# Will this change to a Trainium2 kernel pass its check?

The kernel runs 3 model parts in a row (eva02, sana, gemma270) on the 8 cores of one Trainium2 chip. It is written with Tile and Bass and kept as a source tree under src/, which a build step joins into one file. The check builds it, runs it in the instruction-level simulator with the race detector on, and compares the outputs with a reference. The source before the change passes.

## The change

~~~diff
--- a/src/common/arena.py
+++ b/src/common/arena.py
@@ -7,7 +7,7 @@
     "const": 10624,
     "ring": SLOT_BYTES * SLOTS,
     "early": 34816,
-    "mail": 15616,
+    "mail": 15680,
 }
 REGIONS["work"] = END - BASE - sum(REGIONS.values())
 def region_start(name):
--- a/src/common/exchange.py
+++ b/src/common/exchange.py
@@ -1,5 +1,5 @@
 from concourse.replica_groups import get_cc_xor_peer_info, get_hbm_peer
-from src.common.arena import WIDTH
+from src.common.arena import FP32, WIDTH
 ARMS, CORES = 128, 8
 ENGINES = 8
 def route_to_first(logical):
@@ -32,6 +32,9 @@
         m.nc.gpsimd.remote_dma_broadcast_einops(out, in_, remote_sem=there, local_sem=here, **pattern)
         self.sent[name] = (here, m.nc.gpsimd.remote_dma_broadcast_local_sem_inc, None)
         return (there, 16, None)
+    def hello(self):
+        out = self.box("hello", [128, 8, 2], FP32)
+        return self.spread("hello", out, self.m.const["zero"][:, 0:2], [self.m.const["ones_at"]], repeat="R p c -> S p R c")
     def to_peer(self, name, out, in_, after):
         m, g = self.m, self.m.nc.gpsimd
         there, here = self.semaphores(name)
--- a/src/eva02/attend.py
+++ b/src/eva02/attend.py
@@ -1,4 +1,5 @@
 from concourse import mybir
+from src.common import warm
 from src.eva02 import peaks
 OP = mybir.AluOpType
 ACT = mybir.ActivationFunctionType
@@ -58,10 +59,12 @@
 def run(m, L, cols, after_rows):
     for tile in range(8):
         peaks.find(m, L, 0, tile, 2 * (tile % 3))
+        warm.keep(m, 7, 1)
         if tile == 4:
             peaks.to_row(m, L, 0, 0, 6)
-    peaks.find(m, L, 1, 0, 4, False)
+    peaks.score(m, L, 1, 0, 4)
     peaks.to_row(m, L, 0, 1, 7)
+    peaks.reduce(m, L, 1, 0, 4, False)
     after_rows()
     scores(m, L, 0)
     scores(m, L, 1)
--- a/src/eva02/layer.py
+++ b/src/eva02/layer.py
@@ -15,7 +15,7 @@
         m.dve.mark(m.nc.vector.memset(L.zhT[0 : C.OLD, g, C.HID_KT - 1, :], 0.0))
 def begin(m, L):
     L.rstd_at, L.z_at, L.turned, L.hT_at = {}, {}, {}, {0: [], 1: []}
-    L.raw_at, L.products_at, L.turn_free, L.turns, L.arm_at, L.row_at, L.peak_at, L.mix_at = {}, {}, [None, None], 0, {}, {}, {}, {}
+    L.scored, L.raw_at, L.products_at, L.turn_free, L.turns, L.arm_at, L.row_at, L.peak_at, L.mix_at = {}, {}, {}, [None, None], 0, {}, {}, {}, {}
     L.p_at, L.p_free = [None] * 3, [None] * 3
 def projections(m, L, cols):
     act, dve = m.act, m.dve
--- a/src/eva02/peaks.py
+++ b/src/eva02/peaks.py
@@ -1,20 +1,24 @@
 from concourse import mybir
 OP = mybir.AluOpType
 ROW = (64, 0)
-def find(m, L, h, tile, pair, whole=True):
-    q, k, v = L.arm["q"], L.arm["k"], m.nc.vector
-    done = []
+def score(m, L, h, tile, pair):
+    q, k = L.arm["q"], L.arm["k"]
     for half in range(2):
         m.pe.wait(L.arm_at["q", tile // 4], L.arm_at["k", half])
         m.bank_wait(pair + half)
         rhs = k[:, h, half * 512 : half * 512 + 512]
-        done.append(m.pe.mark(m.nc.tensor.matmul(m.psum.bank(pair + half), q[:, h, tile * 128 : (tile + 1) * 128], rhs, start=True, stop=True)))
+        inst = m.nc.tensor.matmul(m.psum.bank(pair + half), q[:, h, tile * 128 : (tile + 1) * 128], rhs, start=True, stop=True)
+        L.scored[h, tile, half] = m.pe.mark(inst)
+def reduce(m, L, h, tile, pair, whole):
     for half in range(1 if whole else 2):
-        m.dve.wait(done[1] if whole else done[half])
+        m.dve.wait(L.scored[h, tile, 1 if whole else half])
         src = m.psum.banks(pair, 2).rearrange("p a b -> p (a b)") if whole else m.psum.bank(pair + half)
-        mark = m.dve.mark(v.tensor_reduce(L.peak[:, h, tile, half : half + 1], src, mybir.AxisListType.X, OP.max))
+        mark = m.dve.mark(m.nc.vector.tensor_reduce(L.peak[:, h, tile, half : half + 1], src, mybir.AxisListType.X, OP.max))
         m.bank_free(mark, *((pair, pair + 1) if whole else (pair + half,)))
     L.peak_at[h, tile] = mark
+def find(m, L, h, tile, pair, whole=True):
+    score(m, L, h, tile, pair)
+    reduce(m, L, h, tile, pair, whole)
 def to_row(m, L, h, half, bank):
     tiles = range(half * 4, half * 4 + 4)
     four = slice(half * 4, half * 4 + 4)
--- a/src/eva02/project.py
+++ b/src/eva02/project.py
@@ -26,7 +26,7 @@
         L.mo.piece(half, L.x1[:, cols], done)
         warm.keep(m, 7, 4, marks[half], done)
     L.mo.close(C.EPS)
-    warm.keep(m, 7, 4, L.mo.joined)
+    warm.keep(m, 7, 2, L.mo.joined)
 def turn_own(m, L, cols):
     m.act.wait(cols.ready)
     m.dve.wait(cols.ready)
--- a/src/sana/layer.py
+++ b/src/sana/layer.py
@@ -3,16 +3,18 @@
 def run(m, L, cols, rows, meanwhile):
     L.m1.close(C.EPS)
     warm.keep(m, 7, 4)
-    warm.keep(m, 7, 4, L.m1.joined)
+    warm.keep(m, 7, 2, L.m1.joined)
     norm_in.turned(m, L, cols)
     m.dve.mark(m.nc.vector.memset(L.part, 0.0))
     qkv.keys(m, L, rows)
     qkv.values(m, L, rows)
     qkv.state(m, L)
     got = mix.trade(m, L)
-    qkv.queries(m, L, cols)
+    qkv.queries(m, L, cols, meanwhile)
     mix.total(m, L, got)
-    meanwhile()
+    meanwhile(3)
+    warm.keep(m, 7, 4)
+    warm.keep(m, 7, 8, got)
     mix.shares(m, L)
     ffn.clear_old(m, L)
     project.project(m, L, rows)
--- a/src/sana/mix.py
+++ b/src/sana/mix.py
@@ -21,20 +21,17 @@
             rows, at = slice(32 * j, 32 * j + 32), slice(g * C.WITH_SUM, (g + 1) * C.WITH_SUM)
             inst[j] = t.matmul(m.psum.bank(j)[:, at], L.qT[rows, g, :], L.state[rows, at], start=True, stop=True)
     done = [m.pe.mark(i) for i in inst]
-    sums = [m.psum.bank(j, C.STATE).rearrange("p (g e) -> p g e", e=C.WITH_SUM) for j in range(4)]
-    for j in range(4):
-        m.dve.wait(done[j])
-        mark = m.dve.mark(v.tensor_scalar(L.den[:, j, :], sums[j][:, :, C.HEAD], C.MIX_EPS, None, OP.add))
-    m.dve.wait(mark)
+    sums = m.psum.banks(0, 4)[:, :, 0 : C.STATE].rearrange("p j (g e) -> p j g e", e=C.WITH_SUM)
+    m.dve.wait(*done)
+    m.dve.wait(m.dve.mark(v.tensor_scalar(L.den, sums[:, :, :, C.HEAD], C.MIX_EPS, None, OP.add)))
     m.dve.wait(m.dve.mark(v.reciprocal(L.den, L.den)))
-    out = L.mix.rearrange("p (g j e) -> p g j e", j=4, e=C.HEAD)
-    for j in range(4):
-        over = L.den[:, j, :].unsqueeze(2).to_broadcast([128, C.GROUPS, C.HEAD])
-        mark = m.dve.mark(v.tensor_tensor(out[:, :, j, :], sums[j][:, :, 0 : C.HEAD], over, OP.mult))
-        m.bank_free(mark, j)
+    out = L.mix.rearrange("p (g j e) -> p j g e", j=4, e=C.HEAD)
     L.mixT_at = []
-    for bank, lane, ks in ((4, m.act, range(0, 5)), (5, m.dve, range(5, 9))):
-        done = turn.blocks(m, bank, [L.mix[:, k * 128 : (k + 1) * 128] for k in ks], [mark])
-        src = m.psum.half_words(bank, len(ks) * 128).rearrange("p (k t) -> p k t", t=128)
-        L.mixT_at.append(turn.out_plain(m, lane, L.mixT[:, ks[0] : ks[-1] + 1, :], src, bank, done))
+    for bank, lane, a, b in ((4, m.act, 0, 4), (5, m.dve, 4, 9)):
+        over = L.den[:, :, a:b].unsqueeze(3).to_broadcast([128, 4, b - a, C.HEAD])
+        mark = m.dve.mark(v.tensor_tensor(out[:, :, a:b, :], sums[:, :, a:b, 0 : C.HEAD], over, OP.mult))
+        turned = turn.blocks(m, bank, [L.mix[:, k * 128 : (k + 1) * 128] for k in range(a, b)], [mark])
+        src = m.psum.half_words(bank, (b - a) * 128).rearrange("p (k t) -> p k t", t=128)
+        L.mixT_at += [turn.out_plain(m, lane, L.mixT[:, a:b, :], src, bank, turned)] * (b - a)
+    m.bank_free(mark, 0, 1, 2, 3)
 
--- a/src/sana/project.py
+++ b/src/sana/project.py
@@ -8,7 +8,7 @@
     for c in range(C.CHUNKS):
         w = m.stream.use(f"s_o{c}")
         a, b = c * C.CHUNK, (c + 1) * C.CHUNK
-        done = dense.group(m, c, C.CHUNK, lambda k: L.mixT[:, k, :], lambda k: w[:, k, :], range(C.KT), rows.row("sana_b_o", a, b), lambda k: L.mixT_at)
+        done = dense.group(m, c, C.CHUNK, lambda k: L.mixT[:, k, :], lambda k: w[:, k, :], range(C.KT), rows.row("sana_b_o", a, b), lambda k: L.mixT_at[k])
         m.stream.done(f"s_o{c}", done)
         m.dve.wait(done)
         for lo, hi in ((a, min(b, C.Y_WIDTH)), (C.Y_WIDTH, b)):
@@ -19,7 +19,7 @@
         L.m2.piece(c, L.x1[:, a:b], mark)
     warm.keep(m, 7, 4, mark)
     L.m2.close(C.EPS)
-    warm.keep(m, 7, 4, L.m2.joined)
+    warm.keep(m, 7, 2, L.m2.joined)
 def turned(m, L, cols):
     m.act.wait(cols.ready)
     m.dve.wait(cols.ready)
--- a/src/sana/qkv.py
+++ b/src/sana/qkv.py
@@ -34,7 +34,7 @@
     m.dve.wait(m.pe.mark(inst))
     L.part_at = m.dve.mark(m.nc.vector.tensor_copy(L.part[:, 0 : C.STATE], m.psum.bank(6, C.STATE)))
     m.bank_free(L.part_at, 6)
-def queries(m, L, cols):
+def queries(m, L, cols, between):
     L.qT_at = []
     for c in range(C.CHUNKS):
         w = m.stream.use(f"s_q{c}")
@@ -46,4 +46,5 @@
             mark = m.act.mark(m.nc.scalar.activation(L.qT[:, c * 3 + t, :], src, ACT.Relu, bias=cols.col("sana_b_q", c * 3 + t), scale=1.0))
         m.bank_free(mark, c)
         L.qT_at.append(mark)
+        between(c)
 
--- a/src/schedule.py
+++ b/src/schedule.py
@@ -40,6 +40,7 @@
         tokens.load_trig(m, E)
         tokens.load_all(m, E)
         consts.build(m)
+        hello = m.exchange.hello()
         for x in (cols, scols, gcols):
             x.clear()
         cols.load(m.act)
@@ -51,6 +52,7 @@
         attend.run(m, E, cols, rows.clear)
         m.preload("Silu")
         m.stream.issue(upto=m.stream.loads[14].name)
+        m.sp.wait(hello)
         load_cache(m, G, "k", E.early_free)
         tokens.load_own(m, E)
         rows.load(m.sp, ROWS)
@@ -65,10 +67,11 @@
         there = [m.exchange.to_first("y0", y0_all, E.y, E.y_at)]
     with m.section("sana"):
         m.preload("Gelu_apprx_tanh")
-        def while_state_travels():
-            gemma_tables.build(m, G, gcols)
-            for i in range(len(cache.GROUPS)):
-                cache.turn_keys(m, G, i, 3 + i % 4, (m.act, m.dve)[i % 2])
+        def while_state_travels(i):
+            if i == 3:
+                return gemma_tables.build(m, G, gcols)
+            for n in range(3 * i, 3 * i + 3 + (i == 2)):
+                cache.turn_keys(m, G, n, 4 + n % 3, m.dve)
         sana.run(m, S, scols, rows, while_state_travels)
         m.stream.issue()
         m.exchange.await_at_first(there[0], y0_all)
~~~

## Review

The diff adds Exchange.hello, a new spread from const "zero" into a box "hello" of 128x8x2 FP32, waiting on "ones_at". The first question, taken from that hunk: how do spread, box and semaphores in src/common/exchange.py place the bytes, take semaphores, and count arrivals and local sends?

~~~text
$ cat -n src/common/exchange.py | sed -n '1,75p'
1	from concourse.replica_groups import get_cc_xor_peer_info, get_hbm_peer
2	from src.common.arena import WIDTH
3	ARMS, CORES = 128, 8
4	ENGINES = 8
5	def route_to_first(logical):
6	    peer = get_cc_xor_peer_info(logical, logical % CORES)
7	    mask, kept = peer.peer_dma_mask, 0
8	    for bit in range(16):
9	        if mask >> bit & 1 and kept.bit_count() < ENGINES:
10	            kept |= 1 << bit
11	    assert kept.bit_count() == ENGINES
12	    return peer.peer_pid, peer.peer_routing_id, kept
13	class Exchange:
14	    PAIR_ENGINES = 16
15	    def __init__(self, m):
16	        self.m = m
17	        self.at = 0
18	        self.sent = {}
19	    def box(self, name, shape, dtype):
20	        n = WIDTH[dtype]
21	        for d in shape[1:]:
22	            n *= d
23	        t = self.m.sbuf.place(name, shape, dtype, "mail", self.at)
24	        self.at += -(-n // 32) * 32
25	        return t
26	    def semaphores(self, name):
27	        return self.m.tc.alloc_semaphore(f"{name}_there"), self.m.tc.alloc_semaphore(f"{name}_here")
28	    def spread(self, name, out, in_, after, **pattern):
29	        m = self.m
30	        there, here = self.semaphores(name)
31	        m.pool.wait(*after)
32	        m.nc.gpsimd.remote_dma_broadcast_einops(out, in_, remote_sem=there, local_sem=here, **pattern)
33	        self.sent[name] = (here, m.nc.gpsimd.remote_dma_broadcast_local_sem_inc, None)
34	        return (there, 16, None)
35	    def to_peer(self, name, out, in_, after):
36	        m, g = self.m, self.m.nc.gpsimd
37	        there, here = self.semaphores(name)
38	        m.pool.wait(*after)
39	        for arm in g.switch_core_id(n=ARMS):
40	            peer = get_hbm_peer(arm.pa)
41	            assert peer.peer_dma_mask.bit_count() == self.PAIR_ENGINES
42	            g.remote_dma(out, in_, there, here, peer.peer_pid, peer.peer_routing_id, peer.peer_dma_mask)
43	        self.sent[name] = (here, self.PAIR_ENGINES, None)
44	        return (there, self.PAIR_ENGINES, None)
45	    def to_first(self, name, whole, in_, after):
46	        m, g = self.m, self.m.nc.gpsimd
47	        there, here = self.semaphores(name)
48	        m.pool.wait(*after)
49	        for arm in g.switch_core_id(n=ARMS):
50	            rank = arm.logical % CORES
51	            if rank:
52	                g.remote_dma(whole[rank * 128 : (rank + 1) * 128, :], in_, there, here, *route_to_first(arm.logical))
53	            else:
54	                g.sem_inc(here, ENGINES)
55	        self.sent[name] = (here, ENGINES, None)
56	        m.named.append(whole)
57	        return there
58	    def await_at_first(self, there, whole):
59	        m, s = self.m, self.m.nc.sync
60	        total = (CORES - 1) * ENGINES
61	        s.wait_ge(there, (s.partition_id() == 0) * total)
62	        s.clobber_nop([s.lower_ap(whole)])
63	        m.also[m.sp.mark(s.nop())] = [whole]
64	    def settle(self, *arrivals):
65	        self.m.pool.wait(*self.sent.values(), *arrivals)
~~~

Lines 19-34 answer: box advances self.at by 64 bytes for hello, spread allocates two semaphores, makes the pool lane wait on after, and registers the send under self.sent; settle at 64-65 waits on each entry of sent. From the schedule.py hunk: where does hello stand against the consts build, the sp wait, load_cache and settle?

~~~text
$ cat -n src/schedule.py | sed -n '1,80p'
1	from src.common import consts, order
2	from src.common.arena import Shelf
3	from src.common.exchange import Exchange
4	from src.common.machine import Machine
5	from src.common.stream import Stream
6	from src.eva02 import attend, layer as eva02, project, tokens
7	from src.eva02.plan import Plan as EvaPlan, loads as eva_loads
8	from src.gemma270 import cache, layer as gemma, tables as gemma_tables
9	from src.gemma270.plan import Plan as GemmaPlan, cols as gemma_cols, load_cache, loads as gemma_loads
10	from src.sana import layer as sana, norm_in
11	from src.sana.plan import Plan as SanaPlan, loads as sana_loads
12	EVA_COLS = [("eva02_g_a", 8), ("eva02_b_a", 8), ("eva02_g_m", 8), ("eva02_b_m", 8), ("eva02_g_hid", 11), ("eva02_b_hid", 11), ("eva02_b_q", 1), ("eva02_b_k", 1), ("eva02_b_v", 1)]
13	SANA_COLS = [("sana_g_a", 9), ("sana_b_a", 9), ("sana_g_m", 9), ("sana_b_m", 9), ("sana_b_q", 9), ("sana_b_mup", 12)]
14	ROWS = [("eva02_b_gate", 0, 0), ("sana_b_o", 0, 1344), ("eva02_b_up", 32, 0), ("sana_b_mdown", 32, 1344)]
15	ROWS += [("sana_b_k", 64, 0), ("sana_b_v", 64, 1152), ("eva02_b_o", 96, 0), ("eva02_b_down", 96, 1024)]
16	def store(nc, out, sent, own):
17	    for rows, target in order.halves(own, order.blocks(out[:, :])[0]):
18	        nc.sync.dma_start(out=target, in_=rows)
19	    target = out[:, :].rearrange("(i s r) d -> i s r d", s=8, r=2)
20	    source = sent.rearrange("(s r i) d -> i s r d", s=8, r=2)
21	    nc.sync.dma_start(out=target[:, 1:8], in_=source[:, 1:8], cond=nc.sync.partition_id() == 0)
22	def program(tc, ins, outs):
23	    nc = tc.nc
24	    y0_all = nc.dram_tensor("y0_all", [1024, 1024], outs[0].dtype)[:, :]
25	    y1_all = nc.dram_tensor("y1_all", [1024, 1152], outs[0].dtype)[:, :]
26	    m = Machine(tc, ins)
27	    m.stream, m.exchange = Stream(m), Exchange(m)
28	    m.stream.plan(eva_loads(ins) + sana_loads(ins) + gemma_loads(ins))
29	    E = EvaPlan(m)
30	    S = SanaPlan(m, E.y)
31	    G = GemmaPlan(m, S.y)
32	    shelf = Shelf(m.sbuf, "c", "const")
33	    consts.place(m, shelf)
34	    cols = consts.Columns(m, shelf, "e", EVA_COLS)
35	    scols = consts.Columns(m, shelf, "s", SANA_COLS)
36	    gcols = consts.Columns(m, shelf, "g", gemma_cols())
37	    rows = consts.Rows(m, shelf, 2496)
38	    with m.section("eva02"):
39	        consts.load(m, m.act)
40	        tokens.load_trig(m, E)
41	        tokens.load_all(m, E)
42	        consts.build(m)
43	        for x in (cols, scols, gcols):
44	            x.clear()
45	        cols.load(m.act)
46	        eva02.begin(m, E)
47	        eva02.fill(m, E)
48	        tokens.tables(m, E)
49	        cols.turn(3)
50	        eva02.projections(m, E, cols)
51	        attend.run(m, E, cols, rows.clear)
52	        m.preload("Silu")
53	        m.stream.issue(upto=m.stream.loads[14].name)
54	        load_cache(m, G, "k", E.early_free)
55	        tokens.load_own(m, E)
56	        rows.load(m.sp, ROWS)
57	        scols.load(m.sp)
58	        gcols.load(m.sp)
59	        project.trade(m, E)
60	        scols.turn(3)
61	        gcols.turn(4)
62	        eva02.rest(m, E, cols, rows, lambda half, mark: norm_in.moments(m, S, half, mark))
63	        load_cache(m, G, "v", [E.recv_at])
64	        m.stream.issue(upto="s_up0")
65	        there = [m.exchange.to_first("y0", y0_all, E.y, E.y_at)]
66	    with m.section("sana"):
67	        m.preload("Gelu_apprx_tanh")
68	        def while_state_travels():
69	            gemma_tables.build(m, G, gcols)
70	            for i in range(len(cache.GROUPS)):
71	                cache.turn_keys(m, G, i, 3 + i % 4, (m.act, m.dve)[i % 2])
72	        sana.run(m, S, scols, rows, while_state_travels)
73	        m.stream.issue()
74	        m.exchange.await_at_first(there[0], y0_all)
75	    store(nc, outs[0], y0_all, E.y)
76	    with m.section("gemma270_attention"):
77	        m.preload("Exp")
78	        there.append(m.exchange.to_first("y1", y1_all, S.y, [S.y_at]))
79	        gemma.attention(m, G, S.y_at)
80	        m.exchange.await_at_first(there[1], y1_all)
~~~

Line 42 builds the constants, and the hunk puts hello straight after it; line 54 loads the key cache after the added sp wait, and these lines show no settle. Following hello's source const "zero" and its guard "ones_at": which engine writes each and in what order, and who calls settle, spread, box or semaphores elsewhere in src?

~~~text
$ grep -rnE '"zero"|ones_at|"ones"|settle\(|\.spread\(|\.box\(|semaphores\(|alloc_semaphore|def keep|local_sem_inc|FP32 =|bank_free\(|"mail"|"work"' src
src/sana/mix.py:6:    return m.exchange.spread("shares", L.shares, L.part, [L.part_at], rearrange="R p (S c) -> S p R c")
src/sana/mix.py:11:    L.state_at = m.exchange.spread("state", L.state, L.total, [m.dve.mark(inst)], repeat="R p c -> S p (R c)")
src/sana/mix.py:34:        m.bank_free(mark, j)
src/sana/project.py:18:        m.bank_free(mark, c)
src/sana/plan.py:8:        assert y0.tensor.manual_sbuf_range[0] == region_start("work") + Y0_AT
src/sana/plan.py:9:        w = Shelf(m.sbuf, "s", "work")
src/sana/plan.py:20:        w2 = Shelf(m.sbuf, "s", "work", mark)
src/sana/plan.py:25:        w3 = Shelf(m.sbuf, "s", "work", mark)
src/sana/plan.py:30:        self.hT_peer = m.exchange.box("s_hT_peer", [128, C.KT, 128], BF16)
src/sana/plan.py:31:        self.part_peer = m.exchange.box("s_part_peer", [128, C.D], BF16)
src/sana/plan.py:32:        self.shares = m.exchange.box("s_shares", [128, 8, C.SHARE], FP32)
src/sana/plan.py:33:        self.state = m.exchange.box("s_state", [128, 8 * C.SHARE], BF16)
src/sana/ffn.py:29:            m.bank_free(L.hidT_at[g][k], bank)
src/sana/ffn.py:48:        m.bank_free(sent[-1], base + c)
src/sana/ffn.py:58:        m.bank_free(L.y_at, base + c)
src/sana/qkv.py:16:        mark = m.act.mark(m.nc.scalar.activation(L.k[:, c * C.CHUNK : (c + 1) * C.CHUNK], m.psum.bank(c, C.CHUNK), ACT.Relu, bias=m.const["zero"][:, 0:1]))
src/sana/qkv.py:17:        m.bank_free(mark, c)
src/sana/qkv.py:25:        m.bank_free(mark, 3 + c)
src/sana/qkv.py:36:    m.bank_free(L.part_at, 6)
src/sana/qkv.py:47:        m.bank_free(mark, c)
src/schedule.py:85:        m.exchange.settle()
src/common/turn.py:22:    m.bank_free(marks[-1], bank)
src/common/turn.py:28:    m.bank_free(mark, bank)
src/common/norm.py:6:    m.pool.wait(m.dve.mark(m.nc.vector.tensor_scalar(out, var, eps, None, OP.add)), m.const["ones_at"])
src/common/warm.py:1:def keep(m, bank, count, *after):
src/common/warm.py:6:    m.bank_free(m.pe.mark(inst), bank)
src/common/arena.py:10:    "mail": 15616,
src/common/arena.py:12:REGIONS["work"] = END - BASE - sum(REGIONS.values())
src/common/stream.py:13:        self.sems = [m.tc.alloc_semaphore(f"slot{i}") for i in range(arena.SLOTS)]
src/common/machine.py:7:        self.sem = tc.alloc_semaphore(f"{name}_count")
src/common/machine.py:31:        self.sem = tc.alloc_semaphore(name)
src/common/machine.py:75:    def bank_free(self, mark, *banks):
src/common/consts.py:18:    for name, n, dtype in (("ones", 128, BF16), ("ones32", 128, FP32), ("zero", 8, FP32), ("minus_half", 16, FP32), ("spare", 8, FP32)):
src/common/consts.py:30:    for name, value in (("ones", 1.0), ("ones32", 1.0), ("zero", 0.0), ("minus_half", -0.5)):
src/common/consts.py:31:        c["ones_at"] = m.pool.mark(nc.gpsimd.memset(c[name], value))
src/common/consts.py:32:    m.pool.wait(c["ones_at"])
src/common/consts.py:92:        m.bank_free(self.ready, bank)
src/common/exchange.py:23:        t = self.m.sbuf.place(name, shape, dtype, "mail", self.at)
src/common/exchange.py:26:    def semaphores(self, name):
src/common/exchange.py:27:        return self.m.tc.alloc_semaphore(f"{name}_there"), self.m.tc.alloc_semaphore(f"{name}_here")
(100 lines in all)
~~~

consts.py 30-32 answers: the pool lane memsets "ones", "ones32", "zero", "minus_half" in that order and ones_at keeps the last mark; schedule.py 85 shows a settle, the listing being cut at 40 of 100 lines. Following bank_free to src/common/machine.py: how do a lane's mark, wait and semaphore, bank_wait and bank_free treat tuples such as hello?

~~~text
$ cat -n src/common/machine.py | sed -n '1,80p'
1	from contextlib import contextmanager
2	from concourse import mybir
3	from src.common import arena
4	class Lane:
5	    def __init__(self, tc, engine, name):
6	        self.e = engine
7	        self.sem = tc.alloc_semaphore(f"{name}_count")
8	        self.n, self.seen, self.section = 0, {}, None
9	    def enter(self, section):
10	        self.n, self.section = 0, section
11	        self.seen = {k: v for k, v in self.seen.items() if k[1] is None}
12	    def mark(self, inst):
13	        inst.then_inc(self.sem, 1)
14	        self.n += 1
15	        return (self.sem, self.n, self.section)
16	    @property
17	    def so_far(self):
18	        return (self.sem, self.n, self.section)
19	    def wait(self, *marks):
20	        for m in marks:
21	            if isinstance(m, list):
22	                self.wait(*m)
23	            elif m is not None and m[2] in (None, self.section):
24	                sem, value, section = m
25	                key = (id(sem), section)
26	                if self.seen.get(key, 0) < value:
27	                    self.e.wait_ge(sem, value)
28	                    self.seen[key] = value
29	class Batch:
30	    def __init__(self, tc, name):
31	        self.sem = tc.alloc_semaphore(name)
32	        self.n = 0
33	    def add(self, lane, out, in_):
34	        lane.e.dma_start(out=out, in_=in_).then_inc(self.sem, 16)
35	        self.n += 16
36	    @property
37	    def all(self):
38	        return (self.sem, self.n, None)
39	class Machine:
40	    def __init__(self, tc, ins):
41	        nc = tc.nc
42	        self.tc, self.nc, self.ins = tc, nc, ins
43	        self.pe = Lane(tc, nc.tensor, "pe")
44	        self.act = Lane(tc, nc.scalar, "act")
45	        self.dve = Lane(tc, nc.vector, "dve")
46	        self.pool = Lane(tc, nc.gpsimd, "pool")
47	        self.sp = Lane(tc, nc.sync, "sp")
48	        self.lanes = (self.pe, self.act, self.dve, self.pool, self.sp)
49	        self.sbuf = arena.Sbuf(nc)
50	        self.psum = arena.Psum(nc)
51	        self.const = {}
52	        self.stream = None
53	        self.exchange = None
54	    @contextmanager
55	    def section(self, name):
56	        done = {}
57	        for lane in self.lanes:
58	            lane.enter(name)
59	        self.psum.free = [None] * 8
60	        before = {i.name for i in self.nc.all_instructions()}
61	        with self.tc.tile_critical(name=name, done=done):
62	            self.also, self.named = {}, []
63	            yield self
64	            body = [i for i in self.nc.all_instructions() if i.name not in before]
65	            mine = [*self.sbuf.touched(body), self.psum.t[:], *self.named]
66	            for lane in self.lanes[:4]:
67	                if lane.n:
68	                    done[(lane.sem, lane.n)] = mine
69	            for (sem, value, _), tensors in self.also.items():
70	                done[(sem, value)] = tensors
71	    def preload(self, function):
72	        self.nc.scalar.preload_act_table(getattr(mybir.ActivationFunctionType, function))
73	    def bank_wait(self, bank):
74	        self.pe.wait(self.psum.free[bank])
75	    def bank_free(self, mark, *banks):
76	        for b in banks:
77	            self.psum.free[b] = mark
~~~

Lines 19-28 and 54-70 answer: wait emits wait_ge when the value is above what the lane has already awaited on that semaphore, and a section declares done marks for four lanes, not for hello. Following remote_dma_broadcast_einops from exchange.py 32: where do the libraries define its element limits, the increments per arrival, and any start-up rule between cores?

~~~text
$ grep -rnE 'remote_dma_broadcast|def tile_critical|def alloc_semaphore|multiple of 512|peer.*(start|ready|boot)|global_barrier|all_core_barrier' lib/concourse
(library or docs, not printed)
~~~

The listing points to bass.py 811-867 for the broadcast and tile_rust.pyi 734 for alloc_semaphore with a fresh flag; it gave no rule yet. From the two semaphores hello adds at exchange.py 27: what do the documents say about semaphore reuse?

~~~text
$ grep -rnE 'fresh|not (yet )?started|starts? (late|before)|alloc_semaphore|local_sem_inc|remote_sem|first remote|16 increments|semaphore race' docs
(library or docs, not printed)
~~~

From exchange.py 27, where hello takes two more semaphores inside a section: when does Tile take them back or clear them?

~~~text
$ cat -n lib/concourse/tile_rust.pyi | sed -n '730,790p'
(library or docs, not printed)
~~~

tile_rust.pyi 734-747 answers: a semaphore taken this way is given back, cleared, as the context ends, unless free_semaphores does it sooner within a critical section. Open: bytes of hello in mail, work shifted by 64, turn_keys banks and order, mixT_at, score. From exchange.py 23 and the arena hunk: who else lies in mail and work, and at which offsets?

~~~text
$ grep -rnE 'Shelf\(|\.box\(|sbuf\.place\(|region_start|^(BASE|END|SLOT|REGIONS)|Y0_AT|Y1_AT|\.part\(|def (take|place|touched|half_words|banks?)\b|assert |GROUPS =|mixT_at|\.qT = |early_free|"early"|shelf\.at|\.keysT|G\.kT|_AT =|mark = w' src
src/sana/mix.py:35:    L.mixT_at = []
src/sana/mix.py:39:        L.mixT_at.append(turn.out_plain(m, lane, L.mixT[:, ks[0] : ks[-1] + 1, :], src, bank, done))
src/sana/config.py:10:GROUPS = HEADS // 4
src/sana/project.py:11:        done = dense.group(m, c, C.CHUNK, lambda k: L.mixT[:, k, :], lambda k: w[:, k, :], range(C.KT), rows.row("sana_b_o", a, b), lambda k: L.mixT_at)
src/sana/plan.py:1:from src.common.arena import BF16, FP32, Shelf, region_start
src/sana/plan.py:4:Y0_AT = 27904
src/sana/plan.py:8:        assert y0.tensor.manual_sbuf_range[0] == region_start("work") + Y0_AT
src/sana/plan.py:9:        w = Shelf(m.sbuf, "s", "work")
src/sana/plan.py:19:        mark = w.at + 1024
src/sana/plan.py:20:        w2 = Shelf(m.sbuf, "s", "work", mark)
src/sana/plan.py:23:        self.qT = w2.put("qT", [128, C.KT, 128], BF16)
src/sana/plan.py:24:        assert w2.at <= Y0_AT, w2.at
src/sana/plan.py:25:        w3 = Shelf(m.sbuf, "s", "work", mark)
src/sana/plan.py:29:        assert w3.at <= Y0_AT, w3.at
src/sana/plan.py:30:        self.hT_peer = m.exchange.box("s_hT_peer", [128, C.KT, 128], BF16)
src/sana/plan.py:31:        self.part_peer = m.exchange.box("s_part_peer", [128, C.D], BF16)
src/sana/plan.py:32:        self.shares = m.exchange.box("s_shares", [128, 8, C.SHARE], FP32)
src/sana/plan.py:33:        self.state = m.exchange.box("s_state", [128, 8 * C.SHARE], BF16)
src/schedule.py:32:    shelf = Shelf(m.sbuf, "c", "const")
src/schedule.py:54:        load_cache(m, G, "k", E.early_free)
src/common/arena.py:4:BASE, END = 16512, 228320
src/common/arena.py:5:SLOT_BYTES, SLOTS = 7168, 15
src/common/arena.py:6:REGIONS = {
src/common/arena.py:9:    "early": 34816,
src/common/arena.py:12:REGIONS["work"] = END - BASE - sum(REGIONS.values())
src/common/arena.py:13:def region_start(name):
src/common/arena.py:25:        assert nc.sbuf_base == END, nc.sbuf_base
src/common/arena.py:26:    def place(self, name, shape, dtype, region, offset):
src/common/arena.py:30:        assert offset % 32 == 0 and offset + n <= REGIONS[region], f"{name}: {offset}+{n} > {REGIONS[region]}"
src/common/arena.py:31:        at = region_start(region) + offset
src/common/arena.py:34:    def touched(self, instructions):
src/common/arena.py:45:        t = self.sbuf.place(f"{self.prefix}_{name}", shape, dtype, self.region, self.at)
src/common/arena.py:52:    def bank(self, b, cols=512):
src/common/arena.py:54:    def banks(self, b, n):
src/common/arena.py:56:    def half_words(self, b, cols=1024):
src/common/stream.py:11:        ring = m.sbuf.place("ring", [128, arena.SLOTS, arena.SLOT_BYTES // 2], BF16, "ring", 0)
src/common/consts.py:12:def place(m, shelf):
src/common/consts.py:95:        assert i < n
src/common/exchange.py:11:    assert kept.bit_count() == ENGINES
src/common/exchange.py:23:        t = self.m.sbuf.place(name, shape, dtype, "mail", self.at)
(62 lines in all)
~~~

arena.py 4-12 and 30 and plan.py 4-29 answer in part: work gets what the other regions leave between BASE and END, place asserts an offset fits its region, and sana's work shelves stop by Y0_AT; eva02 and gemma270 were cut off. From the schedule hunk's G: where do gemma270's cache, turned keys and tables lie, against sana's work shelves and the smaller work?

~~~text
$ cat -n src/gemma270/plan.py | sed -n '1,75p'
1	from src.common.arena import BF16, FP32, Shelf
2	from src.common.machine import Batch
3	from src.common.stream import Load
4	from src.gemma270 import config as C
5	class Plan:
6	    def __init__(self, m, y1):
7	        self.y1 = y1
8	        s = m.sbuf
9	        self.k = s.place("g_k", [128, C.SEQS, C.TILES, 2, 128], BF16, "early", 0)
10	        self.v = s.place("g_v", [128, C.SEQS, C.TILES, 2, 128], BF16, "early", 17408)
11	        w = Shelf(s, "g", "work", 35840)
12	        self.one_plus = w.put("one_plus", [128, 20], FP32)
13	        self.gain = w.put("gain", [128, 5, 2], FP32)
14	        self.rot = w.put("rot", [128, 2, 5, 2], FP32)
15	        self.xT = w.put("xT", [128, C.KT, 2], FP32)
16	        self.sq = w.put("sq", [128, 80], FP32)
17	        self.rstd = w.put("rstd", [128, 5], FP32)
18	        self.diag = w.put("diag", [128, 6, 16], FP32)
19	        self.tmp = w.put("tmp", [128, 80], FP32)
20	        self.h = w.put("h", [128, C.KT, 2], BF16)
21	        self.qkv = w.put("qkv", [128, 12, 2], FP32)
22	        self.a = w.put("a", [128, 5, 2, 2], FP32)
23	        self.b = w.put("b", [128, 5, 2, 2], FP32)
24	        self.q16 = w.put("q16", [128, 2, 2, 4], BF16)
25	        self.k16 = w.put("k16", [128, 2, 2], BF16)
26	        self.prod = w.put("prod", [128, 2, 2, 4], FP32)
27	        self.s = w.put("s", [128, 2, C.TILES + 1, 4], FP32)
28	        self.p = w.put("p", [128, 2, C.TILES + 1, 4], BF16)
29	        self.peak = w.put("peak", [128, 8], FP32)
30	        self.top = w.put("top", [128, 8], FP32)
31	        self.sums = w.put("sums", [128, 8], FP32)
32	        self.fresh = w.put("fresh", [128, 2, 2, 4], FP32)
33	        self.mix = w.put("mix", [128, 8, 2], BF16)
34	        self.y = w.put("y", [128, C.KT, 2], FP32)
35	        self.xm = w.put("xm", [128, C.KT, 2], FP32)
36	        self.h2 = w.put("h2", [128, C.KT, C.TOKENS], BF16)
37	        self.gelu = w.put("gelu", [128, 2, C.TOKENS], FP32)
38	        self.hid = w.put("hid", [128, 2, C.TOKENS], BF16)
39	        self.part = w.put("part", [128, C.KT, C.TOKENS], FP32)
40	        self.fin = w.put("fin", [128, C.KT, C.TOKENS], FP32)
41	        self.out16 = w.put("out16", [128, C.KT, C.TOKENS], BF16)
42	        self.rows = w.put("rows", [128, C.D], BF16)
43	        self.all = m.exchange.box("g_all", [128, 8, C.KT, 2], FP32)
44	        self.parts = m.exchange.box("g_parts", [128, 8, C.KT * C.TOKENS], FP32)
45	def cols():
46	    n = lambda x: "gemma270_" + x
47	    return [(n("g_a"), 5), (n("g_a2"), 5), (n("g_m"), 5), (n("g_m2"), 5), (n("g_qn"), 2), (n("g_kn"), 2), (n("cos"), 1), (n("sin"), 1)]
48	def ktiles(w, a, b, rows=None):
49	    lo, hi = rows or (0, w.shape[0])
50	    return w[lo:hi, a:b].rearrange("(k p) n -> p k n", p=128)
51	def loads(ins):
52	    w = {k: ins["gemma270_w_" + k] for k in ("q", "k", "v", "o", "gate", "up", "down")}
53	    return [
54	        Load("g_q0", [(0, [128, 5, 640], ktiles(w["q"], 0, 640))]),
55	        Load("g_q1k", [(0, [128, 5, 384], ktiles(w["q"], 640, 1024)), (1920, [128, 5, 256], ktiles(w["k"], 0, 256))]),
56	        Load("g_vg", [(0, [128, 5, 256], ktiles(w["v"], 0, 256)), (1280, [128, 5, 256], ktiles(w["gate"], 0, 256))]),
57	        Load("g_o0", [(0, [128, 5, 640], ktiles(w["o"], 0, 640, (0, 640)))]),
58	        Load("g_o1d", [(0, [128, 3, 640], ktiles(w["o"], 0, 640, (640, 1024))), (1920, [128, 2, 640], ktiles(w["down"], 0, 640))]),
59	        Load("g_up", [(0, [128, 5, 256], ktiles(w["up"], 0, 256))]),
60	    ]
61	def load_cache(m, L, which, after):
62	    m.sp.wait(*after)
63	    L.kv_at = getattr(L, "kv_at", {})
64	    for n, dst in ((which, getattr(L, which)),):
65	        for b in range(C.SEQS):
66	            batch = Batch(m.tc, f"cache_{n}{b}")
67	            src = m.ins[f"gemma270_{n}_past"][b, 0].rearrange("(t p) (f e) -> p t f e", p=128, f=2)
68	            batch.add(m.sp, dst[:, b, :, :, :].rearrange("p t f e -> p t (f e)"), src.rearrange("p t f e -> p t (f e)"))
69	            L.kv_at[n, b] = batch.all
~~~

Plan lines 9-12 answer: cached keys lie in "early" at 0, tables in work from 35840, and no separate turned tile is listed. From the schedule hunk's cache.turn_keys, moved before queries end, with a group count of 10: how many GROUPS exist, what does turn_keys write and wait on, and which banks does it hold?

~~~text
$ cat -n src/gemma270/cache.py | sed -n '1,60p'
1	from src.common import turn
2	from src.gemma270 import config as C
3	GROUPS = [(b, t, min(t + 4, C.TILES)) for b in range(C.SEQS) for t in range(0, C.TILES, 4)]
4	def turn_keys(m, L, group, bank, lane):
5	    b, t0, t1 = GROUPS[group]
6	    sources = [L.k[:, b, t, f, :] for t in range(t0, t1) for f in range(2)]
7	    done = turn.blocks(m, bank, sources, [L.kv_at["k", b]])
8	    src = m.psum.half_words(bank, len(sources) * 128)
9	    dst = L.k[:, b, t0:t1, :, :].rearrange("p t f e -> p (t f e)")
10	    L.keys_at = getattr(L, "keys_at", []) + [turn.out_plain(m, lane, dst, src, bank, done)]
~~~

cache.py 3-10 answers: turn_keys works in place on L.k after kv_at, in one bank, and GROUPS counts SEQS times ceil(TILES/4). Open: warm.keep in attend.run, to_row between score and reduce, mixT_at[k], work's top. From the attend.run, mix and project hunks: what do keep, to_row, blocks and group wait on and read?

~~~text
$ grep -rnE '\bfour\b|range\(count|const\["(ones|spare)|bank_wait|m\.pe\.wait|pe\.wait\(|def (keep|blocks|group|to_row)\b|^(SEQS|TILES|KT|STATE|GROUPS|WITH_SUM|SHARE) |^SEQS|^TILES|m\.psum\.bank\(bank|\.peak\[' src
src/sana/mix.py:15:    m.pe.wait(L.state_at, L.qT_at)
src/sana/mix.py:18:        m.bank_wait(j)
src/sana/config.py:3:KT = D // 128
src/sana/config.py:9:WITH_SUM = HEAD + 1
src/sana/config.py:10:GROUPS = HEADS // 4
src/sana/config.py:11:STATE = GROUPS * WITH_SUM
src/sana/config.py:12:SHARE = -(-STATE // 8)
src/sana/ffn.py:26:                src = m.psum.bank(bank)[rows, i * 128 : (i + 1) * 128]
src/sana/qkv.py:28:    m.pe.wait(L.k_at, L.v_at)
src/sana/qkv.py:29:    m.bank_wait(6)
src/common/turn.py:4:def blocks(m, bank, sources, after=()):
src/common/turn.py:5:    m.pe.wait(m.const["eye_at"], *after)
src/common/turn.py:6:    m.bank_wait(bank)
src/common/norm.py:6:    m.pool.wait(m.dve.mark(m.nc.vector.tensor_scalar(out, var, eps, None, OP.add)), m.const["ones_at"])
src/common/warm.py:1:def keep(m, bank, count, *after):
src/common/warm.py:2:    m.pe.wait(*after)
src/common/warm.py:3:    m.bank_wait(bank)
src/common/warm.py:4:    for _ in range(count):
src/common/warm.py:5:        inst = m.nc.tensor.matmul(m.psum.bank(bank), m.const["eye"], m.const["spare_row"], start=True, stop=True)
src/common/stream.py:33:        self.m.pe.wait(load.ready)
src/common/stream.py:37:        self.m.pe.wait(load.ready)
src/common/order.py:2:def blocks(t):
src/common/machine.py:73:    def bank_wait(self, bank):
src/common/machine.py:74:        self.pe.wait(self.psum.free[bank])
src/common/consts.py:58:        self.m.pe.wait(self.loaded, self.m.const["hot_at"])
src/common/consts.py:86:        m.pe.wait(self.loaded, m.const["eye_at"])
src/common/consts.py:87:        m.bank_wait(bank)
src/common/dense.py:1:def group(m, bank, cols, lhs, rhs, tiles, bias=None, ready=lambda k: None, first=True, last=True):
src/common/dense.py:3:    out = m.psum.bank(bank, cols)
src/common/dense.py:5:        m.bank_wait(bank)
src/common/dense.py:7:        m.pe.wait(ready(k))
src/common/dense.py:14:    m.bank_wait(bank)
src/common/dense.py:17:            m.pe.wait(ready(k))
src/common/dense.py:19:            out = m.psum.bank(bank)[0 : w.shape[1], i * 128 : (i + 1) * 128]
src/gemma270/config.py:3:SEQS, CORES = 2, 8
src/gemma270/config.py:5:KT = D // 128
src/gemma270/config.py:6:TILES = PAST // 128
src/gemma270/project.py:7:    m.pe.wait(L.mix_at)
src/gemma270/project.py:8:    m.bank_wait(2)
src/gemma270/rms.py:9:    m.pe.wait(after, m.const["ones_at"])
(110 lines in all)
~~~

warm.py 1-5 answers: keep waits only on after and the bank, then reads const "eye" and "spare_row"; dense.py 7 and 17 wait on ready(k); to_row did not show. attend.run's keep passes no after and runs ahead of after_rows, which is rows.clear. Where are spare_row and eye written, and is that before attend.run?

~~~text
$ grep -rnE 'spare|eye|hot|class |def (build|place|clear|load|turn|__init__)|memset|pool\.|dve\.|pe\.|ready' src/common/consts.py
12:def place(m, shelf):
15:    c["eye32"] = c["raw"][:, 0:128]
17:    c["eye"], c["swap"] = c["pair"][:, 0:128], c["pair"][:, 128:256]
18:    for name, n, dtype in (("ones", 128, BF16), ("ones32", 128, FP32), ("zero", 8, FP32), ("minus_half", 16, FP32), ("spare", 8, FP32)):
20:    c["hot"] = shelf.put("hot", [128, 4, 128], BF16)
21:    c["spare_row"] = c["hot"].rearrange("p a b -> p (a b)")
22:def load(m, lane):
23:    table = m.nc.inline_tensor(np.concatenate([np.eye(128, dtype=np.float32), swap_matrix()], axis=1), name="eye_swap")
25:    batch = Batch(m.tc, "eye_load")
27:    m.const["eye32_at"] = batch.all
28:def build(m):
31:        c["ones_at"] = m.pool.mark(nc.gpsimd.memset(c[name], value))
32:    m.pool.wait(c["ones_at"])
33:    m.pool.mark(nc.gpsimd.tensor_tensor(c["spare"][:, 0:1], c["ones32"][:, 0:1], c["minus_half"][:, 0:1], OP.pow))
34:    hot = c["hot"]
35:    m.dve.wait(m.dve.mark(nc.vector.memset(hot, 0.0)))
37:        c["hot_at"] = m.dve.mark(nc.vector.memset(hot[32 * i : 32 * i + 1, i, :], 1.0))
38:    m.dve.wait(c["eye32_at"])
39:    c["eye_at"] = m.dve.mark(nc.vector.tensor_copy(c["pair"], c["raw"]))
40:class Rows:
41:    def __init__(self, m, shelf, width):
45:    def clear(self):
46:        self.zeroed = self.m.pool.mark(self.m.nc.gpsimd.memset(self.t, 0.0))
47:    def load(self, lane, names):
58:        self.m.pe.wait(self.loaded, self.m.const["hot_at"])
59:        return self.m.const["hot"][:, part // 32, :], self.t[:, col + a : col + b]
60:class Columns:
61:    def __init__(self, m, shelf, group, names):
70:    def clear(self):
71:        self.zeroed = self.m.pool.mark(self.m.nc.gpsimd.memset(self.raw, 0.0))
72:    def load(self, lane):
84:    def turn(self, bank):
86:        m.pe.wait(self.loaded, m.const["eye_at"])
89:        done = m.pe.mark(m.nc.tensor.transpose(out, self.raw[0 : self.total, :], m.const["eye"][0 : self.total, 0 : self.total]))
91:        self.ready = m.act.mark(m.nc.scalar.copy(self.t, out))
92:        m.bank_free(self.ready, bank)
~~~

consts.py 17-39 answers: DVE writes hot, aliased as spare_row, and then eye, whose eye_at Columns.turn passes to PE's wait at 86, called at schedule.py 49 before attend.run. Still open: the eva02 plan's work top, to_row's body, TILES being 17, and the broadcast's encoding. The question left is how the check on the changed kernel ends.

## Verdict

1. The change adds hello, moves key turning between query chunks, regroups the mix, splits find and adds warm matmuls.
2. Hello: its source zero precedes the last ones_at memset on the pool lane (consts.py 30-32). It takes its own two semaphores (exchange.py 27-34). sp awaits the arrivals; settle awaits the local count (exchange.py 64-65, schedule.py 85). The pool issues hello right after schedule.py 42, ahead of the sp wait near 54, so a cycle is unlikely.
3. Memory: box adds 64 bytes and mail grows by 64. Work falls from 43232 to 43168. Sana's Y0_AT assert is relative to work. The eva02 top was not read: open, likely slack.
4. Warm in attend.run: keep reads hot and eye without a wait of its own; by Columns.turn at schedule.py 49 PE has awaited eye_at, which follows hot on DVE (consts.py 35-39, 86).
5. turn_keys: kv_at and bank_wait guard it (cache.py 7, turn.py 5-6); it works in place. Ten groups need TILES from 17 to 20; 17 is likely, from the 17408-byte offset of v; open.
6. Mix: each mixT_at[k] is awaited per k (dense.py 7); bank_free follows the last DVE read of banks 0-3.
7. score/reduce: banks are freed after reduce; to_row's body is open. Weightiest risk is step 3; it likely comes out harmless.

Forecast: passes.

## The check

~~~text
tile_stack_eva02_sana_gemma270.py: 42 modules, 1785 lines
Relative error of output 0 in the simulator: 4.702e-03
Relative error of output 1 in the simulator: 4.268e-03
Relative error of output 2 in the simulator: 5.590e-03
1 passed
~~~

## What the pass rests on

The check passed with errors of 4.702e-03, 4.268e-03 and 5.590e-03, so the open items did not fail. The choice to test is the per-k wait on mixT_at[k] in the project hunk, mixT being copied out by two engines. What else does dense.group make PE wait on before it reads L.mixT?

~~~text
$ cat -n src/common/dense.py | sed -n '1,24p'
1	def group(m, bank, cols, lhs, rhs, tiles, bias=None, ready=lambda k: None, first=True, last=True):
2	    t = m.nc.tensor
3	    out = m.psum.bank(bank, cols)
4	    if first:
5	        m.bank_wait(bank)
6	    for i, k in enumerate(tiles):
7	        m.pe.wait(ready(k))
8	        inst = t.matmul(out, lhs(k), rhs(k), start=first and i == 0, stop=last and bias is None and i == len(tiles) - 1)
9	    if bias is not None:
10	        hot, row = bias
11	        inst = t.matmul(out, hot, row, start=False, stop=last)
12	    return m.pe.mark(inst)
13	def turned(m, bank, lhs, rhs, tiles, ks, ready=lambda k: None):
14	    m.bank_wait(bank)
15	    for i, tile in enumerate(tiles):
16	        for j, k in enumerate(ks):
17	            m.pe.wait(ready(k))
18	            w = lhs(k, tile)
19	            out = m.psum.bank(bank)[0 : w.shape[1], i * 128 : (i + 1) * 128]
20	            inst = m.nc.tensor.matmul(out, w, rhs(k), start=j == 0, stop=j == len(ks) - 1)
21	    return m.pe.mark(inst)
~~~

From the mix hunk, the copies of mixT come from turn.out_plain on act for bank 4 and on dve for bank 5: which mark does out_plain return, and on which lane?

~~~text
$ cat -n src/common/turn.py | sed -n '1,30p'
1	from concourse import mybir
2	OP = mybir.AluOpType
3	ACT = mybir.ActivationFunctionType
4	def blocks(m, bank, sources, after=()):
5	    m.pe.wait(m.const["eye_at"], *after)
6	    m.bank_wait(bank)
7	    out = m.psum.half_words(bank)
8	    for i, src in enumerate(sources):
9	        n = src.shape[1]
10	        inst = m.nc.tensor.transpose(out[0:n, i * 128 : i * 128 + src.shape[0]], src, m.const["eye"][0 : src.shape[0], 0 : src.shape[0]])
11	    return m.pe.mark(inst)
12	def out_scaled(m, lane, bank, pieces, after):
13	    lane.wait(after)
14	    marks = []
15	    for at, dst, scale, bias, *rows in pieces:
16	        src = m.psum.half_words(bank)[rows[0] if rows else slice(0, 128), at : at + dst.shape[1]]
17	        if lane is m.act:
18	            inst = m.nc.scalar.activation(dst, src, ACT.Identity, bias=bias, scale=scale)
19	        else:
20	            inst = m.nc.vector.tensor_scalar(dst, src, scale, bias, OP.mult, OP.add)
21	        marks.append(lane.mark(inst))
22	    m.bank_free(marks[-1], bank)
23	    return marks
24	def out_plain(m, lane, dst, src, bank, after):
25	    lane.wait(after)
26	    inst = m.nc.scalar.copy(dst, src) if lane is m.act else m.nc.vector.tensor_copy(dst, src)
27	    mark = lane.mark(inst)
28	    m.bank_free(mark, bank)
29	    return mark
30	def normalized(m, moments, x, z, out, pieces, scale, bias, again=()):
~~~

From the project hunk that passes L.mixT_at[k] to dense.group: which waits does PE meet in src/sana/project.py before the group, and does any of them reach past the last DVE copy of mixT?

~~~text
$ cat -n src/sana/project.py | sed -n '1,24p'
1	from concourse import mybir
2	from src.common import dense, turn, warm
3	from src.common.norm import Moments
4	from src.sana import config as C
5	OP = mybir.AluOpType
6	def project(m, L, rows):
7	    L.m2 = Moments(m, L.shelf, "s_m2", C.CHUNKS)
8	    for c in range(C.CHUNKS):
9	        w = m.stream.use(f"s_o{c}")
10	        a, b = c * C.CHUNK, (c + 1) * C.CHUNK
11	        done = dense.group(m, c, C.CHUNK, lambda k: L.mixT[:, k, :], lambda k: w[:, k, :], range(C.KT), rows.row("sana_b_o", a, b), lambda k: L.mixT_at[k])
12	        m.stream.done(f"s_o{c}", done)
13	        m.dve.wait(done)
14	        for lo, hi in ((a, min(b, C.Y_WIDTH)), (C.Y_WIDTH, b)):
15	            if lo < hi:
16	                y = L.y0[:, lo % C.Y_WIDTH : lo % C.Y_WIDTH + hi - lo]
17	                mark = m.dve.mark(m.nc.vector.tensor_tensor(L.x1[:, lo:hi], m.psum.bank(c)[:, lo - a : hi - a], y, OP.add))
18	        m.bank_free(mark, c)
19	        L.m2.piece(c, L.x1[:, a:b], mark)
20	    warm.keep(m, 7, 4, mark)
21	    L.m2.close(C.EPS)
22	    warm.keep(m, 7, 2, L.m2.joined)
23	def turned(m, L, cols):
24	    m.act.wait(cols.ready)
~~~

project.py 6-13 answers: before the first chunk PE waits on the weight load, the bank mark and ready(k), and bank 0's mark is the multiply in mix.py, which precedes the DVE copy of mixT. The trial asks how the check responds when PE awaits mixT_at[0], the act copy, for each k.

In the changed mix.shares, act copies mixT tiles 0 to 3 from bank 4 and DVE copies tiles 4 to 8 from bank 5. The list L.mixT_at holds one mark per tile, and dense.group waits on ready(k) at dense.py 7. With index 0 for each k, PE awaits the act copy for each k. The bank wait covers just the DVE multiply, ahead of the copy. PE may then read tiles 4 to 8 with no order behind the DVE tensor_copy, so the run should fail on that pair.

~~~diff
--- a/src/sana/project.py
+++ b/src/sana/project.py
@@ -8,7 +8,7 @@
     for c in range(C.CHUNKS):
         w = m.stream.use(f"s_o{c}")
         a, b = c * C.CHUNK, (c + 1) * C.CHUNK
-        done = dense.group(m, c, C.CHUNK, lambda k: L.mixT[:, k, :], lambda k: w[:, k, :], range(C.KT), rows.row("sana_b_o", a, b), lambda k: L.mixT_at[k])
+        done = dense.group(m, c, C.CHUNK, lambda k: L.mixT[:, k, :], lambda k: w[:, k, :], range(C.KT), rows.row("sana_b_o", a, b), lambda k: L.mixT_at[0])
         m.stream.done(f"s_o{c}", done)
         m.dve.wait(done)
         for lo, hi in ((a, min(b, C.Y_WIDTH)), (C.Y_WIDTH, b)):
~~~

The build should succeed and the run should end in a data race: likely RaceCondition between the DVE tensor_copy into mixT tiles 4 to 8 and a PE matmul of project. An uninitialized read of mixT is the less likely text.

~~~text
tile_stack_eva02_sana_gemma270.py: 42 modules, 1785 lines
E   concourse.bass_interp.WorkerRaceCondition: Worker process crashed during simulation: 1 (exit code 1), 2 (exit code 1), 3 (exit code 1), 4 (exit code 1), 5 (exit code 1), 6 (exit code 1), 7 (exit code 1), 8 (exit code 1)
E   Worker 1 raised bass_rust.RaceCondition: Single-core race (core 0)
E   READ(timed_kernel/s_mixT_140) without proper synchronization with prior op WRITE(timed_kernel/s_mixT_140) which is DVE instruction #190, but this READ is only synchronized with DVE instructions through #189.
E   Prior Instruction I-3318 : DVE TensorCopy wait:S[pe_count]>=163 out=[dt.bfloat16@timed_kernel/s_mixT_140_set+512:[[1152, 128], [1, 640]]] in=[dt.bfloat16@banks_set+5120:[[8192, 128], [1, 640]]]  update:S[dve_count]++1 layer=timed_kernel
E   Current Instruction I-3330 :  PE Matmult out=[dt.float32@banks_set:[[4096, 128], [1, 384]]] in=[dt.bfloat16@timed_kernel/ring_94_set+30208:[[53760, 128], [1, 384]], dt.bfloat16@timed_kernel/s_mixT_140_set+512:[[1152, 128], [1, 128]]] start_tensor_calc=False stop_tensor_calc=False tile_size=(128, 128) tile_position=(0, 0)  layer=timed_kernel
E   Prior WRITE AP: PhysicalAccessPattern(ap=[[1152, 128], [1, 640]], offset=512, dtype=dt.bfloat16, dynamic_ap_info=None, memref='timed_kernel/s_mixT_140', memsetref='timed_kernel/s_mixT_140_set', shape_register=None, bass_ap=None)
E   Current READ AP: PhysicalAccessPattern(ap=[[1152, 128], [1, 128]], offset=512, dtype=dt.bfloat16, dynamic_ap_info=None, memref='timed_kernel/s_mixT_140', memsetref='timed_kernel/s_mixT_140_set', shape_register=None, bass_ap=None)
E   Shadow view of prior WRITE:1582
E   Shadow view of current READ:509
E   Prior Instruction Traceback:
E     File "test_sim_stack_eva02_sana_gemma270.py", line 1161, in test_tile_stack_eva02_sana_gemma270
E       _rtest()
E     File "test_sim_stack_eva02_sana_gemma270.py", line 867, in test_tile_stack_eva02_sana_gemma270
E       _ret = tile_stack_eva02_sana_gemma270_kernel(tc, ins, outs)
E     File "src/main.py:13, in tile_stack_eva02_sana_gemma270_kernel
E       schedule__program(tc, ins, outs)
E     File "src/schedule.py:75, in schedule__program
E       sana_layer__run(m, S, scols, rows, while_state_travels)
E     File "src/sana/layer.py:18, in sana_layer__run
E       sana_mix__shares(m, L)
E     File "src/sana/mix.py:35, in sana_mix__shares
E       L.mixT_at += [common_turn__out_plain(m, lane, L.mixT[:, a:b, :], src, bank, turned)] * (b - a)
E     File "src/common/turn.py:26, in common_turn__out_plain
E       inst = m.nc.scalar.copy(dst, src) if lane is m.act else m.nc.vector.tensor_copy(dst, src)
E   Current Instruction Traceback:
E     File "test_sim_stack_eva02_sana_gemma270.py", line 1161, in test_tile_stack_eva02_sana_gemma270
E       _rtest()
E     File "test_sim_stack_eva02_sana_gemma270.py", line 867, in test_tile_stack_eva02_sana_gemma270
E       _ret = tile_stack_eva02_sana_gemma270_kernel(tc, ins, outs)
E     File "src/main.py:13, in tile_stack_eva02_sana_gemma270_kernel
E       schedule__program(tc, ins, outs)
E     File "src/schedule.py:75, in schedule__program
E       sana_layer__run(m, S, scols, rows, while_state_travels)
E     File "src/sana/layer.py:20, in sana_layer__run
E       sana_project__project(m, L, rows)
E     File "src/sana/project.py:11, in sana_project__project
E       done = common_dense__group(m, c, sana_config__CHUNK, lambda k: L.mixT[:, k, :], lambda k: w[:, k, :], range(sana_config__KT), rows.row("sana_b_o", a, b), lambda k: L.mixT_at[0])
E     File "src/common/dense.py:8, in common_dense__group
E       inst = t.matmul(out, lhs(k), rhs(k), start=first and i == 0, stop=last and bias is None and i == len(tiles) - 1)
E   caused by RuntimeError: in instruction I-3330: OpDebugInfo(OpDebugInfoData { op_name: None, tensorizer_id: None, filename: Some("tile_stack_eva02_sana_gemma270.py"), lineno: Some(722), bass_funcname: Some("common_dense__group"), kernel_name: Some("test_tile_stack_eva02_sana_gemma270:timed_kernel"), 
E   (The other workers' errors are in this exception's `raised`, and on stderr.)
1 failed
~~~

## Why

In src/sana/mix.py the changed shares copies tiles 0 to 3 of L.mixT on act from bank 4 and tiles 4 to 8 on DVE from bank 5; L.mixT_at holds for each tile the mark of its copy. In dense.group PE waits on that mark before the matmul that reads the tile. The changed kernel passed; with index 0 for each k, RaceCondition named DVE instruction #190, the TensorCopy into s_mixT, and a PE Matmult reading at offset 512, synchronized with DVE only through #189. The runs do not isolate hello, the moved turn_keys, the split find or the added warm.keep.

In these runs, PE reads of mixT held when PE waited on the copying lane's mark, singly or within the whole list, and failed when act's was the only copy mark awaited.

Read before the verdict: src/common/exchange.py:1-75, src/schedule.py:1-80, src/common/machine.py:1-80, lib/concourse/tile_rust.pyi:730-790, src/gemma270/plan.py:1-75, src/gemma270/cache.py:1-60.
